# Will this change to a Trainium2 kernel pass its check?

The kernel runs 3 model parts in a row (siglip, confl, internlm) on the 8 cores of one Trainium2 chip. It is written with Tile and Bass and kept as a source tree under src/, which a build step joins into one file. The check builds it, runs it in the instruction-level simulator with the race detector on, and compares the outputs with a reference. The source before the change passes.

## The change

~~~diff
--- a/src/common/exchange.py
+++ b/src/common/exchange.py
@@ -3,7 +3,6 @@
     return nc.gpsimd.remote_dma_broadcast_einops(out, src, remote_sem=sem, local_sem=s.sent, repeat="R p f -> S p R f")
 def scatter(nc, s, out, src, sem):
     return nc.gpsimd.remote_dma_broadcast_einops(out, src, remote_sem=sem, local_sem=s.sent, rearrange="R (S i) u f -> S (R i) u f")
-def credit(nc, s, sem, *bufs):
-    i = nc.gpsimd.remote_sem_update_broadcast(sem, s.sent, release=list(bufs))
-    assert i.ins.remote_sem_inc() == ARRIVE, i.ins.remote_sem_inc()
+def prepare(nc, s):
+    nc.gpsimd.remote_sem_update_broadcast(s.hello, s.sent, release=[])
 
--- a/src/common/sems.py
+++ b/src/common/sems.py
@@ -1,12 +1,12 @@
 LOCAL = """zero up_pe up_act dn_pe dn_act dn_dve at_s at_m at_e at_r at_p at_t
-at_c at_v at_x con_pool con_dve col_act fin fin1 fin2 fin3 pw_in
+at_c at_v at_x con_pool con_dve col_dve fin fin1 fin2 fin3 pw_in
 vec_in1 vec_in2 vec_in3 qk_pe qk_dve qk_act v_pe
 v_act v_dve res_pe h1_act h1_dve vec_in cst_dve vec_pe vec_dve rot_pe rot_dve
 rot_act tab_pe tab_dve norm_in row_in glu_pe glu_act glu_dve cv_pe cv_dve cv_tr
 cv_act sent norm_in2 kt_pe kt_act il_pe il_dve il_act il_sq fold_dve il_fold
 fold_pe fold_w fold_k hand_pe y_dve""".split()
 HALVES = ["own_pe", "own_dve", "own_act", "res_in"]
-REMOTE = ["gat0", "gat1", "sct00", "sct01", "sct10", "sct11", "conv", "yout0", "yout1", "yout2", "last", "free"]
+REMOTE = ["gat0", "gat1", "sct00", "sct01", "sct10", "sct11", "conv", "yout0", "yout1", "yout2", "last", "free", "hello"]
 class Sems:
     def __init__(self, tc):
         for n in LOCAL:
--- a/src/confl/plan.py
+++ b/src/confl/plan.py
@@ -39,7 +39,7 @@
 def norm_rows(nc, s, ins, rows):
     for i, n in enumerate(NORM):
         for j in range(2):
-            nc.gpsimd.dma_start(out=rows[2 * i + j, :], in_=ins["confl_" + ("g_", "b_")[j] + n]).then_inc(s.row_in, 16)
+            nc.sync.dma_start(out=rows[2 * i + j, :], in_=ins["confl_" + ("g_", "b_")[j] + n]).then_inc(s.row_in, 16)
 def norms(nc, a, s, rows):
     nc.sync.wait_ge(s.row_in, 160)
     for g in range(4):
--- a/src/prologue.py
+++ b/src/prologue.py
@@ -1,4 +1,4 @@
-from src.common import consts, vectors
+from src.common import consts, exchange, vectors
 from src.common.exchange import ARRIVE
 from src.confl import plan as cplan
 from src.internlm import plan as iplan
@@ -11,7 +11,7 @@
     vectors.load(nc.sync, vs, a["rowS"], s.vec_in, slice(splan.FIRST))
     splan.load(nc, a, stream, ins)
     consts.make(nc, a, s)
-    qkv.clear(nc, a, s)
+    exchange.prepare(nc, s)
     cplan.vectors(vc, vt, ins)
     iplan.vectors(vc, vt, ins)
     cplan.vectors_pid(vc, ins, pid)
@@ -22,15 +22,15 @@
     nc.tensor.wait_ge(s.con_dve, 1)
     ps = a.f32(7, vs.w)
     vectors.columns(nc, a, vs, a["rowS"], ps, (s.vec_in, 16 * splan.FIRST), s.vec_pe, slice(0, 18))
-    nc.scalar.wait_ge(s.vec_pe, 1)
-    nc.scalar.copy(a["biasA"][:, :], ps[:, 0:9])
-    nc.scalar.copy(a["gainA"][:, :], ps[:, 9:18]).then_inc(s.col_act, 1)
+    nc.vector.wait_ge(s.vec_pe, 1)
+    nc.vector.tensor_copy(a["biasA"][:, :], ps[:, 0:9])
+    nc.vector.tensor_copy(a["gainA"][:, :], ps[:, 9:18]).then_inc(s.col_dve, 1)
     return pid
 def weights(nc, a, s, stream, ins, rows):
-    splan.load_rows(nc, a, s, stream, ins)
     cplan.norm_rows(nc, s, ins, rows)
     nc.sync.wait_ge(s.gat[1], ARRIVE)
     splan.load_rest(nc, a, s, stream, ins)
+    splan.load_rows(nc, a, s, stream, ins)
     cplan.load(nc, a, stream, ins)
     cplan.norms(nc, a, s, rows)
 def later(nc, a, s, stream, ins):
@@ -64,7 +64,7 @@
     iplan.values(nc, a, stream, ins, 6, 8)
 def columns(nc, a, s, vs, vt, vc):
     ps = a.f32(7, vs.w)
-    nc.tensor.wait_ge(s.col_act, 1)
+    nc.tensor.wait_ge(s.col_dve, 1)
     vectors.columns(nc, a, vs, a["rowS"], ps, (s.vec_in1, 16 * (len(vs.loads) - splan.FIRST)), s.vec_pe, slice(18, None))
     vectors.keep(nc, ps, a["vecS"][:, 0 : vs.w], (s.vec_pe, 2), s.vec_dve)
     for i, (vec, row, sem, out) in enumerate(((vt, "rowT", s.vec_in3, "taps"), (vc, "rowC", s.vec_in2, "vecC"))):
--- a/src/schedule.py
+++ b/src/schedule.py
@@ -175,7 +175,8 @@
         nc.scalar.wait_ge(s.yout2, 16 * 4)
         nc.scalar.wait_ge(s.il_dve, 13)
         nc.scalar.nop().then_inc(s.fin3, 1)
-        nc.gpsimd.wait_ge(s.sent, 16 * (24 + 14 + 16 + 4 + 4))
+        nc.gpsimd.wait_ge(s.sent, 16 * (1 + 24 + 14 + 16 + 4 + 4))
+        nc.gpsimd.wait_ge(s.hello, 16)
         nc.gpsimd.wait_ge(s.last, 16 * 4)
         nc.gpsimd.nop().then_inc(s.fin2, 1)
     for i in (0, 2, 1):
--- a/src/siglip/plan.py
+++ b/src/siglip/plan.py
@@ -15,13 +15,13 @@
 def load(nc, a, stream, ins):
     g = lambda n: ins[f"siglip_{n}"]
     for i, n in enumerate(("w_q", "w_k", "w_v")):
-        stream.load(nc.sync, WQ + i, a["sw_qkv"][:, i, :, :], rows(g(n), 9))
+        stream.load(nc.scalar, WQ + i, a["sw_qkv"][:, i, :, :], rows(g(n), 9))
 def load_rows(nc, a, s, stream, ins):
     g = lambda n: ins[f"siglip_{n}"]
     for i, n in ((BO, "b_o"), (BD, "b_down")):
         stream.load(nc.sync, i, a["brow"][:, i - BO, :], g(n).rearrange("(g w) -> g w", g=4))
     for i, n in enumerate(("g_m", "b_m")):
-        spread(nc.gpsimd, a["normS"][:, i, :], g(n), s.norm_in)
+        spread(nc.sync, a["normS"][:, i, :], g(n), s.norm_in)
 def load_rest(nc, a, s, stream, ins):
     g = lambda n: ins[f"siglip_{n}"]
     put = lambda i, out, in_: stream.load(nc.sync, i, out, in_)
--- a/src/siglip/qkv.py
+++ b/src/siglip/qkv.py
@@ -7,14 +7,13 @@
 ACT = mybir.ActivationFunctionType
 BANKS = (4, 7, 5, 6)
 def clear(nc, a, s):
-    nc.gpsimd.wait_ge(s.con_pool, 1)
     for n in ("sw_o", "qT", "kT", "mixT"):
         x = nc.gpsimd.memset(a[n][64:128, :, :], 0.0)
     x.then_inc(s.zero, 1)
 FOLD = 3
 def fold(nc, a, s, stream, part):
     t, w, ps, bias = nc.tensor, a["sw_qkv"], a.f32(FOLD, 6), a["biasA"]
-    t.wait_ge(s.col_act, 1)
+    t.wait_ge(s.col_dve, 1)
     t.wait_ge(*stream.at(plan.WQ + part))
     for hd in range(HEADS):
         out = ps[0:DH, 2 * part + hd : 2 * part + hd + 1]
@@ -22,12 +21,11 @@
             x = t.matmul(out, w[:, part, c, hd * DH : hd * DH + DH], bias[:, c : c + 1], start=c == 0, stop=c == K - 1, skip_group_check=True)
     part == 2 and x.then_inc(s.fold_pe, 1)
 def scale(nc, a, s, stream, i):
-    nc.vector.wait_ge(s.col_act, 1)
     nc.vector.wait_ge(*stream.at(plan.WQ + i))
     gain = a["gainA"][:, :].unsqueeze(2).broadcast_to([128, K, QKV])
     nc.vector.tensor_tensor(a["sg_qkv"][:, i, :, :], a["sw_qkv"][:, i, :, :], gain, ALU.mult).then_inc(s.fold_w, 1)
 def scale_k(nc, a, s, stream):
-    nc.scalar.wait_ge(s.col_act, 1)
+    nc.scalar.wait_ge(s.col_dve, 1)
     nc.scalar.wait_ge(*stream.at(plan.WK))
     for c in range(K):
         x = nc.scalar.activation(a["sg_qkv"][:, 1, c, :], a["sw_qkv"][:, 1, c, :], ACT.Copy, scale=a["gainA"][:, c : c + 1])
--- a/src/siglip/start.py
+++ b/src/siglip/start.py
@@ -11,6 +11,7 @@
         entry.settle(nc, a, s, h)
         own.launch(nc, a, s, h, -1, W, h == 0)
         qkv.scale(nc, a, s, stream, 2 * h)
+    qkv.clear(nc, a, s)
     qkv.scale_k(nc, a, s, stream)
     for part in range(3):
         qkv.fold(nc, a, s, stream, part)
~~~

## Review

The diff moves qkv.clear out of the setup in src/prologue.py, drops its con_pool wait, and turns col_act into col_dve. In what order do the setup calls, the column copies, weights and the later column loads issue?

~~~text
$ cat -n src/prologue.py | sed -n '1,80p'
1	from src.common import consts, vectors
2	from src.common.exchange import ARRIVE
3	from src.confl import plan as cplan
4	from src.internlm import plan as iplan
5	from src.siglip import entry, qkv
6	from src.siglip import plan as splan
7	def first(nc, a, s, stream, ins, vs, vc, vt):
8	    pid = nc.scalar.partition_id()
9	    entry.load(nc, a, s, ins, pid)
10	    splan.vectors(vs, ins)
11	    vectors.load(nc.sync, vs, a["rowS"], s.vec_in, slice(splan.FIRST))
12	    splan.load(nc, a, stream, ins)
13	    consts.make(nc, a, s)
14	    qkv.clear(nc, a, s)
15	    cplan.vectors(vc, vt, ins)
16	    iplan.vectors(vc, vt, ins)
17	    cplan.vectors_pid(vc, ins, pid)
18	    vectors.load(nc.sync, vs, a["rowS"], s.vec_in1, slice(splan.FIRST, None))
19	    vectors.load(nc.sync, vt, a["rowT"], s.vec_in3)
20	    vectors.load(nc.sync, vc, a["rowC"], s.vec_in2, slice(-cplan.PIDS))
21	    vectors.load(nc.scalar, vc, a["rowC"], s.vec_in2, slice(-cplan.PIDS, None))
22	    nc.tensor.wait_ge(s.con_dve, 1)
23	    ps = a.f32(7, vs.w)
24	    vectors.columns(nc, a, vs, a["rowS"], ps, (s.vec_in, 16 * splan.FIRST), s.vec_pe, slice(0, 18))
25	    nc.scalar.wait_ge(s.vec_pe, 1)
26	    nc.scalar.copy(a["biasA"][:, :], ps[:, 0:9])
27	    nc.scalar.copy(a["gainA"][:, :], ps[:, 9:18]).then_inc(s.col_act, 1)
28	    return pid
29	def weights(nc, a, s, stream, ins, rows):
30	    splan.load_rows(nc, a, s, stream, ins)
31	    cplan.norm_rows(nc, s, ins, rows)
32	    nc.sync.wait_ge(s.gat[1], ARRIVE)
33	    splan.load_rest(nc, a, s, stream, ins)
34	    cplan.load(nc, a, stream, ins)
35	    cplan.norms(nc, a, s, rows)
36	def later(nc, a, s, stream, ins):
37	    wait = lambda sem, n: nc.sync.wait_ge(sem, ARRIVE * n)
38	    nc.sync.wait_ge(s.vec_pe, 4)
39	    wait(s.gat[1], 2)
40	    iplan.keys(nc, a, stream, ins, range(1))
41	    wait(s.sct[0][1], 2)
42	    iplan.keys(nc, a, stream, ins, range(1, 4))
43	    wait(s.sct[1][1], 2)
44	    iplan.values(nc, a, stream, ins, 0, 2)
45	    wait(s.sct[0][1], 3)
46	    iplan.keys(nc, a, stream, ins, range(4, 6))
47	    wait(s.sct[1][1], 3)
48	    iplan.values(nc, a, stream, ins, 2, 3)
49	    iplan.keys(nc, a, stream, ins, range(6, 7))
50	    wait(s.gat[1], 4)
51	    iplan.values(nc, a, stream, ins, 4, 6)
52	    cplan.load_last(nc, a, stream, ins, cplan.F2UP)
53	    wait(s.sct[1][1], 4)
54	    cplan.load_last(nc, a, stream, ins, cplan.F2DOWN)
55	    wait(s.gat[1], 5)
56	    iplan.weights(nc, a, stream, ins, range(1))
57	    iplan.keys(nc, a, stream, ins, range(7, 8))
58	    wait(s.conv, 1)
59	    iplan.weights(nc, a, stream, ins, range(1, 3))
60	    wait(s.sct[1][1], 5)
61	    iplan.last(nc, a, stream, ins)
62	    wait(s.sct[1][1], 6)
63	    iplan.values(nc, a, stream, ins, 3, 4)
64	    iplan.values(nc, a, stream, ins, 6, 8)
65	def columns(nc, a, s, vs, vt, vc):
66	    ps = a.f32(7, vs.w)
67	    nc.tensor.wait_ge(s.col_act, 1)
68	    vectors.columns(nc, a, vs, a["rowS"], ps, (s.vec_in1, 16 * (len(vs.loads) - splan.FIRST)), s.vec_pe, slice(18, None))
69	    vectors.keep(nc, ps, a["vecS"][:, 0 : vs.w], (s.vec_pe, 2), s.vec_dve)
70	    for i, (vec, row, sem, out) in enumerate(((vt, "rowT", s.vec_in3, "taps"), (vc, "rowC", s.vec_in2, "vecC"))):
71	        ps = a.f32((2, 4)[i], vec.w)
72	        vectors.columns(nc, a, vec, a[row], ps, (sem, 16 * len(vec.loads)), s.vec_pe)
73	        vectors.keep(nc, ps, a[out][:, 0 : vec.w], (s.vec_pe, 3 + i), s.vec_dve)
74	    for eng in (nc.scalar, nc.vector, nc.tensor):
75	        eng.wait_ge(s.vec_dve, 3)
~~~

The lines put clear at 14, columns at 22 to 27, weights at 29 to 35 with the gat[1] wait at 32; engines inside the called functions were not shown. Following the names in the diff: where in src/ are col_act, zero, con_pool, credit, hello, sent, norm_in, row_in, brow, BO and BD used?

~~~text
$ grep -rnE 'col_act|s\.zero|con_pool|credit|hello|s\.sent|norm_in|row_in|brow|\bBO\b|\bBD\b|norm_rows|fin2|clear\(|s\.free|normS|prologue\.' src
src/prologue.py:14:    qkv.clear(nc, a, s)
src/prologue.py:27:    nc.scalar.copy(a["gainA"][:, :], ps[:, 9:18]).then_inc(s.col_act, 1)
src/prologue.py:31:    cplan.norm_rows(nc, s, ins, rows)
src/prologue.py:67:    nc.tensor.wait_ge(s.col_act, 1)
src/schedule.py:43:    cqkv.clear(nc, a, s)
src/schedule.py:162:    done = {(s.fin, 1): [full[0][:, :]], (s.fin1, 1): [full[2][:, :]], (s.fin3, 1): [full[1][:, :]], (s.fin2, 1): a.listed(None, range(8)) + [norms[:, :]]}
src/schedule.py:164:        pid = prologue.first(nc, a, s, stream, ins, vs, vc, vt)
src/schedule.py:165:        start.run(nc, a, s, stream, a["vecS"][:, vs.col["b_q"] :], lambda: prologue.columns(nc, a, s, vs, vt, vc))
src/schedule.py:166:        prologue.weights(nc, a, s, stream, ins, norms[:, :])
src/schedule.py:167:        prologue.later(nc, a, s, stream, ins)
src/schedule.py:178:        nc.gpsimd.wait_ge(s.sent, 16 * (24 + 14 + 16 + 4 + 4))
src/schedule.py:180:        nc.gpsimd.nop().then_inc(s.fin2, 1)
src/internlm/mix.py:34:    sem, rounds = ((s.sct[1][0], 7), (s.sct[1][1], 7), (s.conv, 2), (s.free, 1))[n]
src/common/outputs.py:6:        nc.gpsimd.remote_dma_broadcast_einops(out, part, remote_sem=sem, local_sem=s.sent, repeat="R u i w -> S R u i w")
src/common/outputs.py:9:    nc.gpsimd.remote_dma_broadcast_einops(every, part, remote_sem=sem, local_sem=s.sent, repeat="R q i w -> S (R i) q w")
src/common/consts.py:9:    p.affine_select(ident[:, :], ident[:, :], [[-1, 128]], ALU.is_equal, 0.0, base=0, channel_multiplier=1).then_inc(s.con_pool, 1)
src/common/consts.py:12:    v.wait_ge(s.con_pool, 1)
src/common/plan.py:18:                ("vecC", F, 128, 64), ("taps", F, 128, 17), ("brow", BF, 4, 8, 288), ("qkvb", F, 128, 6))
src/common/plan.py:44:    yield chain(86272, 94464, ("normS", BF, 128, 2, 288), ("normL", BF, 128, 10, 256))
src/common/own.py:22:    t.matmul(ps, ones(a, h, k)[1][:, :], a["brow"][:, BIAS[k], 0:W], start=not direct, stop=False, skip_group_check=True)
src/common/exchange.py:3:    return nc.gpsimd.remote_dma_broadcast_einops(out, src, remote_sem=sem, local_sem=s.sent, repeat="R p f -> S p R f")
src/common/exchange.py:5:    return nc.gpsimd.remote_dma_broadcast_einops(out, src, remote_sem=sem, local_sem=s.sent, rearrange="R (S i) u f -> S (R i) u f")
src/common/exchange.py:6:def credit(nc, s, sem, *bufs):
src/common/exchange.py:7:    i = nc.gpsimd.remote_sem_update_broadcast(sem, s.sent, release=list(bufs))
src/common/sems.py:2:at_c at_v at_x con_pool con_dve col_act fin fin1 fin2 fin3 pw_in
src/common/sems.py:5:rot_act tab_pe tab_dve norm_in row_in glu_pe glu_act glu_dve cv_pe cv_dve cv_tr
src/common/sems.py:6:cv_act sent norm_in2 kt_pe kt_act il_pe il_dve il_act il_sq fold_dve il_fold
src/confl/tables.py:35:    nc.vector.wait_ge(s.norm_in2, 64)
src/confl/plan.py:22:    row = lambda n: put(ROW[n][0], a["brow"][:, ROW[n][1], 0:256], g(n).rearrange("(g w) -> g w", g=4))
src/confl/plan.py:39:def norm_rows(nc, s, ins, rows):
src/confl/plan.py:42:            nc.gpsimd.dma_start(out=rows[2 * i + j, :], in_=ins["confl_" + ("g_", "b_")[j] + n]).then_inc(s.row_in, 16)
src/confl/plan.py:44:    nc.sync.wait_ge(s.row_in, 160)
src/confl/plan.py:47:        nc.sync.dma_start(out=a["normL"][32 * g : 32 * g + 32, :, :], in_=src).then_inc(s.norm_in2, 16)
src/confl/qkv.py:38:def clear(nc, a, s):
src/siglip/chain.py:9:    own.normalize(nc, a, s, h, 0, W, EPS, a["normS"][:, 0, :], a["normS"][:, 1, :])
src/siglip/attn.py:11:    for load in (plan.BO, plan.BD):
src/siglip/attn.py:13:    nc.vector.wait_ge(s.norm_in, 128)
src/siglip/plan.py:3:WQ, WK, WV, BO, BD, UP, DOWN, DOWN_T, WO = range(9)
src/siglip/plan.py:21:    for i, n in ((BO, "b_o"), (BD, "b_down")):
src/siglip/plan.py:22:        stream.load(nc.sync, i, a["brow"][:, i - BO, :], g(n).rearrange("(g w) -> g w", g=4))
(49 lines in all)
~~~

credit is defined at src/common/exchange.py:6; nine of 49 lines were cut off, so its callers are unsettled. norm_in is waited for at src/siglip/attn.py:13, and BO and BD stand at line 11. Which lines of src/siglip wait for or set col_act, zero, con_pool, fold_w, fold_pe and the streams?

~~~text
$ grep -rnE 'wait_ge|then_inc|dma_start|spread|partition_broadcast|def ' src/siglip
src/siglip/ff.py:6:def up(nc, a, s, stream, h, bias, hooks):
src/siglip/ff.py:10:def down(nc, a, s, stream, h, hooks):
src/siglip/ff.py:13:    nc.tensor.wait_ge(*stream.at(plan.DOWN_T))
src/siglip/chain.py:3:def collect(nc, a, s, h):
src/siglip/chain.py:7:def settle(nc, a, s, h):
src/siglip/start.py:5:def run(nc, a, s, stream, cols, finish):
src/siglip/attn.py:4:def run(nc, a, s, stream):
src/siglip/attn.py:10:        nc.tensor.wait_ge(sem, 2)
src/siglip/attn.py:12:        nc.tensor.wait_ge(*stream.at(load))
src/siglip/attn.py:13:    nc.vector.wait_ge(s.norm_in, 128)
src/siglip/attn.py:18:def project(nc, a, s, stream, h):
src/siglip/plan.py:1:from src.common.vectors import spread
src/siglip/plan.py:5:def vectors(vec, ins):
src/siglip/plan.py:13:def rows(w, k):
src/siglip/plan.py:15:def load(nc, a, stream, ins):
src/siglip/plan.py:19:def load_rows(nc, a, s, stream, ins):
src/siglip/plan.py:24:        spread(nc.gpsimd, a["normS"][:, i, :], g(n), s.norm_in)
src/siglip/plan.py:25:def load_rest(nc, a, s, stream, ins):
src/siglip/plan.py:31:    nc.sync.wait_ge(s.zero, 1)
src/siglip/qkv.py:9:def clear(nc, a, s):
src/siglip/qkv.py:10:    nc.gpsimd.wait_ge(s.con_pool, 1)
src/siglip/qkv.py:13:    x.then_inc(s.zero, 1)
src/siglip/qkv.py:15:def fold(nc, a, s, stream, part):
src/siglip/qkv.py:17:    t.wait_ge(s.col_act, 1)
src/siglip/qkv.py:18:    t.wait_ge(*stream.at(plan.WQ + part))
src/siglip/qkv.py:23:    part == 2 and x.then_inc(s.fold_pe, 1)
src/siglip/qkv.py:24:def scale(nc, a, s, stream, i):
src/siglip/qkv.py:25:    nc.vector.wait_ge(s.col_act, 1)
src/siglip/qkv.py:26:    nc.vector.wait_ge(*stream.at(plan.WQ + i))
src/siglip/qkv.py:28:    nc.vector.tensor_tensor(a["sg_qkv"][:, i, :, :], a["sw_qkv"][:, i, :, :], gain, ALU.mult).then_inc(s.fold_w, 1)
src/siglip/qkv.py:29:def scale_k(nc, a, s, stream):
src/siglip/qkv.py:30:    nc.scalar.wait_ge(s.col_act, 1)
src/siglip/qkv.py:31:    nc.scalar.wait_ge(*stream.at(plan.WK))
src/siglip/qkv.py:34:    x.then_inc(s.fold_k, 1)
src/siglip/qkv.py:35:def biases(nc, a, s, cols):
src/siglip/qkv.py:36:    nc.vector.wait_ge(s.fold_pe, 1)
src/siglip/qkv.py:37:    nc.vector.tensor_tensor(a["qkvb"][0:DH, :], a.f32(FOLD, 6)[0:DH, :], cols[0:DH, 0:6], ALU.add).then_inc(s.fold_dve, 1)
src/siglip/qkv.py:38:def keys(nc, a, s, h):
src/siglip/qkv.py:40:    t.wait_ge(s.gat[h], ARRIVE)
src/siglip/qkv.py:43:        t.wait_ge(*((s.fold_w, 1), (s.fold_k, 1))[i])
(68 lines in all)
~~~

The grep over src/ pointed to src/siglip/attn.py:11 and 13 as places where BO, BD and norm_in are used. Which engines wait for those three loads?

~~~text
$ cat -n src/siglip/attn.py | sed -n '1,60p'
1	from src.common import attention, mlp
2	from src.siglip import chain, plan
3	from src.siglip.config import D, DH
4	def run(nc, a, s, stream):
5	    q = lambda hd, t: a["qT"][:, hd, t * 128 : t * 128 + 128]
6	    k = lambda hd: a["kT"][:, hd, :]
7	    v = lambda c, hd: a["V"][:, c, hd * DH : hd * DH + DH]
8	    mix = lambda hd, h: a["mixT"][0:DH, hd, h * 256 : h * 256 + 256]
9	    for sem in (s.qk_dve, s.qk_act, s.v_act, s.v_dve):
10	        nc.tensor.wait_ge(sem, 2)
11	    for load in (plan.BO, plan.BD):
12	        nc.tensor.wait_ge(*stream.at(load))
13	    nc.vector.wait_ge(s.norm_in, 128)
14	    half0 = project(nc, a, s, stream, 0)
15	    attention.run(nc, a, s, 0, q, k, v, mix, lambda hd: a["qkvb"][0:DH, 4 + hd : 5 + hd], DH, 0, 5, {8: half0[0:3], 9: half0[3:6]})
16	    mlp.down(project(nc, a, s, stream, 1), {})
17	    chain.collect(nc, a, s, 0)
18	def project(nc, a, s, stream, h):
19	    lhs = lambda m, u: a["mixT"][:, m, h * 256 + u * 128 : h * 256 + u * 128 + 128]
20	    ready = [(s.at_x, 2 * h + 1), (s.at_x, 2 * h + 2)]
21	    return mlp.steps(nc, a, s, h, (6 * h, 2 * h, 4 * h), D, lhs, [128, 128], a["sw_o"], ready, stream.at(plan.WO), (1, 2, 4, 5))
~~~

The attn.py lines show nc.tensor waiting for qk_dve, qk_act, v_act and v_dve to reach 2 each and then for BO and BD, and nc.vector waiting for norm_in 128; gat[1] was not in them. spread, imported in src/siglip/plan.py:1, now runs on nc.sync. Which DMAs does it emit, with which increments, and what do columns and load do?

~~~text
$ cat -n src/common/vectors.py | sed -n '1,60p'
1	class Vectors:
2	    def __init__(self):
3	        self.n, self.w, self.col, self.loads, self.cuts = 0, 0, {}, [], []
4	    def add(self, name, ap, k=1, blocks=1, starts=(0,)):
5	        n = ap.shape[0]
6	        self.col[name] = self.w
7	        self.loads.append((self.n, n, ap))
8	        for b in range(blocks):
9	            m = n // blocks
10	            for c in range(k):
11	                self.cuts += [(self.w, self.n + b * m + c, m // k, k, p) for p in starts]
12	                self.w += 1
13	        self.n += n
14	def load(eng, vec, row, sem, part=slice(None)):
15	    for lo, n, ap in vec.loads[part]:
16	        eng.dma_start(out=row[:, lo : lo + n], in_=ap.rearrange("(r n) -> r n", r=1)).then_inc(sem, 16)
17	def columns(nc, a, vec, row, ps, loaded, sem, part=slice(None)):
18	    t, one = nc.tensor, a["ident"][0:1, 0:1]
19	    if not part.start:
20	        t.matmul(ps, a["ident"][:, :], a["sel"][:, 0, 16:17].broadcast_to([128, vec.w]), start=True, stop=True, skip_group_check=True)
21	    t.wait_ge(*loaded)
22	    for w, lo, n, k, p in vec.cuts[part]:
23	        x = t.matmul(ps[p : p + n, w : w + 1], row[:, lo : lo + (n - 1) * k + 1 : k], one, start=True, stop=True, skip_group_check=True)
24	    x.then_inc(sem, 1)
25	def keep(nc, ps, out, ready, sem):
26	    nc.vector.wait_ge(*ready)
27	    nc.vector.tensor_copy(out, ps).then_inc(sem, 1)
28	def spread(eng, out, ap, sem):
29	    W = out.shape[1]
30	    for g in range(4):
31	        row = ap[g * W : g * W + W].rearrange("(r w) -> r w", r=1)
32	        eng.dma_start(out=out[32 * g : 32 * g + 32, :], in_=row.broadcast_to([32, W])).then_inc(sem, 16)
~~~

spread emits four DMAs of 16 each, so two vectors give 2 × 4 × 16 = 128 in norm_in, the count attn.py:13 asks. The grep showed zero set at src/siglip/qkv.py:13 and waited for at src/siglip/plan.py:31. Do the writers of qT and kT in qkv.py, after the moved clear, also wait for zero?

~~~text
$ cat -n src/siglip/qkv.py | sed -n '1,80p'
1	from concourse import mybir
2	from src.common import tokens
3	from src.common.exchange import ARRIVE
4	from src.siglip import plan
5	from src.siglip.config import DH, HEADS, K, QKV, SCALE
6	ALU = mybir.AluOpType
7	ACT = mybir.ActivationFunctionType
8	BANKS = (4, 7, 5, 6)
9	def clear(nc, a, s):
10	    nc.gpsimd.wait_ge(s.con_pool, 1)
11	    for n in ("sw_o", "qT", "kT", "mixT"):
12	        x = nc.gpsimd.memset(a[n][64:128, :, :], 0.0)
13	    x.then_inc(s.zero, 1)
14	FOLD = 3
15	def fold(nc, a, s, stream, part):
16	    t, w, ps, bias = nc.tensor, a["sw_qkv"], a.f32(FOLD, 6), a["biasA"]
17	    t.wait_ge(s.col_act, 1)
18	    t.wait_ge(*stream.at(plan.WQ + part))
19	    for hd in range(HEADS):
20	        out = ps[0:DH, 2 * part + hd : 2 * part + hd + 1]
21	        for c in range(K):
22	            x = t.matmul(out, w[:, part, c, hd * DH : hd * DH + DH], bias[:, c : c + 1], start=c == 0, stop=c == K - 1, skip_group_check=True)
23	    part == 2 and x.then_inc(s.fold_pe, 1)
24	def scale(nc, a, s, stream, i):
25	    nc.vector.wait_ge(s.col_act, 1)
26	    nc.vector.wait_ge(*stream.at(plan.WQ + i))
27	    gain = a["gainA"][:, :].unsqueeze(2).broadcast_to([128, K, QKV])
28	    nc.vector.tensor_tensor(a["sg_qkv"][:, i, :, :], a["sw_qkv"][:, i, :, :], gain, ALU.mult).then_inc(s.fold_w, 1)
29	def scale_k(nc, a, s, stream):
30	    nc.scalar.wait_ge(s.col_act, 1)
31	    nc.scalar.wait_ge(*stream.at(plan.WK))
32	    for c in range(K):
33	        x = nc.scalar.activation(a["sg_qkv"][:, 1, c, :], a["sw_qkv"][:, 1, c, :], ACT.Copy, scale=a["gainA"][:, c : c + 1])
34	    x.then_inc(s.fold_k, 1)
35	def biases(nc, a, s, cols):
36	    nc.vector.wait_ge(s.fold_pe, 1)
37	    nc.vector.tensor_tensor(a["qkvb"][0:DH, :], a.f32(FOLD, 6)[0:DH, :], cols[0:DH, 0:6], ALU.add).then_inc(s.fold_dve, 1)
38	def keys(nc, a, s, h):
39	    t, hall, w = nc.tensor, a[f"hall{h}"], a["sg_qkv"]
40	    t.wait_ge(s.gat[h], ARRIVE)
41	    for g in range(4):
42	        i, hd = g // 2, g % 2
43	        t.wait_ge(*((s.fold_w, 1), (s.fold_k, 1))[i])
44	        if g == 3 and h == 0:
45	            t.wait_ge(s.own_dve[1], 2)
46	        ps = a.f32(BANKS[g])[0:DH, h * 256 : h * 256 + 256]
47	        for c in range(K):
48	            x = t.matmul(ps, w[:, i, c, hd * DH : hd * DH + DH], tokens.half(hall, c), start=c == 0, stop=c == K - 1, skip_group_check=True)
49	        x.then_inc(s.qk_pe, 1)
50	def keep(nc, a, s):
51	    nc.vector.wait_ge(s.fold_dve, 1)
52	    for eng in (nc.vector, nc.scalar, nc.tensor):
53	        eng.wait_ge(s.zero, 1)
54	    for g in range(4):
55	        i, hd = g // 2, g % 2
56	        ps, b = a.f32(BANKS[g])[0:DH, :], a["qkvb"][0:DH, g : g + 1]
57	        if i:
58	            nc.scalar.wait_ge(s.fold_dve, 1)
59	            nc.scalar.wait_ge(s.qk_pe, 5 + g)
60	            nc.scalar.activation(a["kT"][0:DH, hd, :], ps, ACT.Identity, bias=b).then_inc(s.qk_act, 1)
61	        else:
62	            nc.vector.wait_ge(s.qk_pe, 5 + g)
63	            nc.vector.tensor_scalar(a["qT"][0:DH, hd, :], ps, b, SCALE, ALU.add, ALU.mult).then_inc(s.qk_dve, 1)
64	def order(nc, a, s, h):
65	    eng, sem = ((nc.scalar, s.h1_act), (nc.vector, s.h1_dve))[h]
66	    out = a["h1"][:, :, h * 256 : h * 256 + 256].rearrange("p c (u r i) -> p c u r i", u=2, r=8)
67	    src = a[f"hall{h}"][:, :, :].rearrange("p r (c u i) -> p c u r i", u=2, i=16)
68	    eng.wait_ge(s.gat[h], ARRIVE)
69	    (eng.tensor_copy if h else eng.copy)(out, src).then_inc(sem, 1)
70	def values(nc, a, s):
71	    t, h1, w = nc.tensor, a["h1"], a["sg_qkv"]
72	    t.wait_ge(s.fold_w, 2)
73	    t.wait_ge(s.fold_dve, 1)
74	    for u in range(4):
75	        ps = a.f32((u + 2) % 4, QKV)
76	        u % 2 or t.wait_ge(s.h1_dve if u else s.h1_act, 1)
77	        for c in range(K):
78	            x = t.matmul(ps, h1[:, c, u * 128 : u * 128 + 128], w[:, 2, c, :], start=c == 0, stop=c == K - 1)
79	        x.then_inc(s.v_pe, 1)
80	        eng, sem = ((nc.scalar, s.v_act), (nc.vector, s.v_dve))[u % 2]
~~~

Yes: qkv.py:52-53 makes nc.vector, nc.scalar and nc.tensor wait for zero before the qT and kT writes. Lines 36-37 and 51 make nc.vector wait for its own fold_dve, yet scale loses line 25, whose gainA copy moves to nc.vector. What stands between them in src/siglip/start.py, where the last hunk moves clear?

~~~text
$ cat -n src/siglip/start.py | sed -n '1,40p'
1	from src.common import own
2	from src.common.warm import warm
3	from src.siglip import entry, qkv
4	from src.siglip.config import W
5	def run(nc, a, s, stream, cols, finish):
6	    for h in range(2):
7	        entry.statistics(nc, a, s, h)
8	    for h in range(2):
9	        own.average(nc, a, s, h, -1)
10	    for h in range(2):
11	        entry.settle(nc, a, s, h)
12	        own.launch(nc, a, s, h, -1, W, h == 0)
13	        qkv.scale(nc, a, s, stream, 2 * h)
14	    qkv.scale_k(nc, a, s, stream)
15	    for part in range(3):
16	        qkv.fold(nc, a, s, stream, part)
17	    finish()
18	    entry.residual(nc, a)
19	    qkv.biases(nc, a, s, cols)
20	    warm(nc, a, 4, 2)
21	    for h in range(2):
22	        qkv.keys(nc, a, s, h)
23	        qkv.order(nc, a, s, h)
24	    qkv.keep(nc, a, s)
25	    qkv.values(nc, a, s)
~~~

start.py:6-13 puts entry.statistics, own.average, entry.settle and own.launch on the path between the new gainA copy and scale; clear follows own.launch. The import at line 1 leads to own.py. Do average and launch make nc.vector wait for a later increment of its own, and what do they leave ahead of clear on nc.gpsimd?

~~~text
$ cat -n src/common/own.py | sed -n '1,75p'
1	from concourse import mybir
2	from src.common import exchange
3	from src.common.exchange import ARRIVE
4	from src.common.rsqrt import rsqrt
5	ALU = mybir.AluOpType
6	BANK = 5
7	BIAS = (0, 1, 4, 5, 6, 7)
8	DIRECT = ((3, 4), (2, 3, 4, 5))
9	HALVED = (2, 5)
10	def place(a, h, k, W):
11	    return a.f32(BANK + h, W) if k in DIRECT[h] else a["xown"][:, h, 0:W]
12	def ones(a, h, k):
13	    return (a["selh"], a["selgh"]) if k in DIRECT[h] and k in HALVED else (a["sel"], a["selg"])
14	def stat(a, h):
15	    return a.bank[BANK + h][:, 500:502]
16	def seed(nc, a, s, h, k, W):
17	    t, ps, direct = nc.tensor, a.f32(BANK + h, W), k in DIRECT[h]
18	    t.wait_ge(s.own_dve[h], 2 * k + 2)
19	    t.wait_ge(s.own_act[h], sum(j < k for j in DIRECT[h]))
20	    if direct:
21	        t.matmul(ps, a["ident32"][:, :], a["xown"][:, h, 0:W], start=True, stop=False, skip_group_check=True)
22	    t.matmul(ps, ones(a, h, k)[1][:, :], a["brow"][:, BIAS[k], 0:W], start=not direct, stop=False, skip_group_check=True)
23	def total(nc, a, s, h, k, W):
24	    t, ps, recv, sel = nc.tensor, a.f32(BANK + h, W), a[f"recv{h}"], ones(a, h, k)[0]
25	    for u in range(2):
26	        t.wait_ge(s.sct[h][u], ARRIVE * (k + 1))
27	        for g in range(4):
28	            i = t.matmul(ps[32 * g : 32 * g + 32, :], sel[:, u, :], recv[:, u, g * W : g * W + W], start=False, stop=u == 1, skip_group_check=True)
29	    i.then_inc(s.own_pe[h], 1)
30	def add(nc, a, s, h, k, W, factor):
31	    v, x = nc.vector, a["xown"][:, h, 0:W]
32	    v.drain()
33	    v.wait_ge(s.own_pe[h], 2 * k + 2)
34	    if k not in DIRECT[h]:
35	        v.scalar_tensor_tensor(x, a.f32(BANK + h, W), factor, x, ALU.mult, ALU.add)
36	        v.drain()
37	def update(nc, a, s, h, k, W, factor=1.0):
38	    add(nc, a, s, h, k, W, factor)
39	    rows(nc, a, s, h, place(a, h, k, W))
40	def rows(nc, a, s, h, x):
41	    v, st, mv = nc.vector, a["st"][:, h, :], a["mv"][:, h, :]
42	    v.bn_stats(st, x)
43	    v.drain()
44	    v.bn_aggr(mv, st)
45	    v.drain()
46	    v.scalar_tensor_tensor(mv[:, 1:2], mv[:, 0:1], mv[:, 0:1], mv[:, 1:2], ALU.mult, ALU.add).then_inc(s.own_dve[h], 1)
47	def average(nc, a, s, h, k):
48	    nc.tensor.wait_ge(s.own_dve[h], 2 * k + 3)
49	    nc.tensor.matmul(stat(a, h), a["gsum"][:, :], a["mv"][:, h, :], start=True, stop=True, skip_group_check=True).then_inc(s.own_pe[h], 1)
50	def moments(nc, a, s, h, k, eps):
51	    v, ps, tot = nc.vector, stat(a, h), a["tot"][:, h, :]
52	    v.wait_ge(s.own_pe[h], 2 * k + 3)
53	    v.tensor_scalar(tot[:, 1:2], ps[:, 1:2], eps, None, ALU.add)
54	    v.drain()
55	    v.scalar_tensor_tensor(tot[:, 2:3], ps[:, 0:1], ps[:, 0:1], tot[:, 1:2], ALU.mult, ALU.subtract)
56	    return ps[:, 0:1], rsqrt(v, tot[:, 2:3], a["nw"][:, h, :, 0:1])
57	def normalize(nc, a, s, h, k, W, eps, gain, bias):
58	    v, xn, tmp = nc.vector, a[f"xn{h}"][:, 0:W], a[f"tmp{h}"][:, 0:W]
59	    mean, r = moments(nc, a, s, h, k, eps)
60	    v.scalar_tensor_tensor(tmp, place(a, h, k, W), mean, gain, ALU.subtract, ALU.mult)
61	    v.drain()
62	    v.scalar_tensor_tensor(xn, tmp, r, bias, ALU.mult, ALU.add)
63	    turn(nc, a, s, h, W)
64	def turn(nc, a, s, h, W):
65	    v, xn, K = nc.vector, a[f"xn{h}"][:, 0:W], W // 32
66	    v.drain()
67	    v.transpose(a[f"hsend{h}"][:, 0:W].rearrange("p (c t) -> p c t", c=K), xn.rearrange("p (q c) -> p c q", c=K)).then_inc(s.own_dve[h], 1)
68	def save(nc, a, s, h, k, W):
69	    nc.scalar.wait_ge(s.own_dve[h], 2 * k + 4)
70	    nc.scalar.copy(a["xown"][:, h, 0:W], place(a, h, k, W)).then_inc(s.own_act[h], 1)
71	def launch(nc, a, s, h, k, W, hold=True):
72	    nc.gpsimd.wait_ge(s.own_dve[h], 2 * k + 4)
73	    exchange.gather(nc, s, a[f"hall{h}"][:, :, 0:W], a[f"hsend{h}"][:, 0:W], s.gat[h])
74	    if hold:
75	        nc.gpsimd.wait_ge(s.gat[h], ARRIVE * (k + 2))
~~~

own.py:66 shows a v.drain in turn, 54 one in moments and 61 one in normalize; whether entry.settle calls them stays open. Launch leaves the gather at 73 and a gat hold at 75 ahead of clear. The grep placed brow and normS in src/common/plan.py:18 and 44: who shares bytes with sw_o, qT, kT, mixT, gainA and normS there?

~~~text
$ cat -n src/common/plan.py | sed -n '1,80p'
1	from concourse import mybir
2	BF, F = mybir.dt.bfloat16, mybir.dt.float32
3	SLAB = 208896
4	def chain(o, end, *items):
5	    out = {}
6	    for name, dtype, *shape in items:
7	        n = 4 if dtype == F else 2
8	        for s in shape[1:]:
9	            n *= s
10	        out[name] = (o, shape, dtype)
11	        o += -(-n // 32) * 32
12	    assert o <= end, (items[0][0], o, end)
13	    return out
14	def constants():
15	    yield chain(0, 2176, ("ident", BF, 128, 128), ("sel", BF, 128, 2, 32), ("gsum", F, 128, 128), ("selg", BF, 4, 128),
16	                ("perm", BF, 128, 128), ("fold", F, 128, 32), ("ident32", F, 128, 128), ("junk", F, 128, 8), ("ones", F, 128, 1))
17	    yield chain(2176, 11072, ("biasA", BF, 128, 9), ("gainA", F, 128, 9), ("vecS", F, 128, 64),
18	                ("vecC", F, 128, 64), ("taps", F, 128, 17), ("brow", BF, 4, 8, 288), ("qkvb", F, 128, 6))
19	def owner():
20	    both = lambda name, dtype, n: ((name + "0", dtype, 128, n), (name + "1", dtype, 128, n))
21	    yield chain(11072, 22528, ("xown", F, 128, 2, 288), *both("xn", BF, 288), *both("tmp", F, 288),
22	                *both("hsend", BF, 288), ("st", F, 128, 2, 6), ("mv", F, 128, 2, 2), ("tot", F, 128, 2, 4), ("nw", F, 128, 2, 2, 4),
23	                *both("y0_", BF, 288), *both("y1_", BF, 256), ("y2", BF, 128, 256),
24	                ("selh", BF, 128, 2, 32), ("selgh", BF, 4, 128))
25	def exchange():
26	    both = lambda name, *shape: ((name + "0", BF, *shape), (name + "1", BF, *shape))
27	    yield chain(22528, 55296, *both("hall", 128, 8, 288), *both("part", 128, 2, 1152), *both("recv", 128, 2, 1152), *both("hid", 128, 5, 256))
28	    yield chain(50176, 55296, ("y2all", BF, 128, 8, 256))
29	    yield chain(31744, 40960, ("h1", BF, 128, 9, 512))
30	    yield chain(50176, 55296, ("x64", BF, 64, 1152))
31	def scratch():
32	    yield chain(55296, 67776, ("qT", BF, 128, 2, 512), ("kT", BF, 128, 2, 512), ("V", BF, 128, 4, 144), ("P", BF, 128, 3, 512),
33	                ("PT", BF, 128, 2, 512), ("mixT", BF, 128, 2, 512), ("sm", F, 128, 4, 4))
34	    yield chain(55296, 67776, ("rowS", BF, 1, 5632))
35	    yield chain(67776, 86272, ("cs", BF, 128, 2, 4, 32), ("cexp", BF, 128, 8, 128), ("cosT", BF, 128, 512), ("sinT", BF, 128, 512),
36	                ("swap", BF, 128, 128), ("diag", BF, 128, 15, 128), ("uT", BF, 128, 526), ("qraw", BF, 128, 512), ("kraw", BF, 128, 512),
37	                ("vraw", BF, 128, 2, 256), ("rt", F, 128, 2, 256), ("sig", F, 128, 2, 256), ("cst", F, 128, 4, 6), ("cmv", F, 128, 4, 2),
38	                ("csq", F, 128, 2, 4), ("ctot", F, 128, 2, 4), ("cstall", F, 128, 8, 8), ("cn", BF, 128, 4, 128))
39	    yield chain(68288, 70336, ("inverse", BF, 128, 3, 128))
40	    yield chain(67776, 86272, ("it1", F, 128, 256), ("it2", F, 128, 128), ("rot", F, 128, 128), ("prod", F, 128, 256), ("vT", BF, 128, 128),
41	                ("vN", BF, 128, 128), ("qI", BF, 128, 128, 2), ("sT", F, 128, 256), ("im", F, 128, 4), ("isum", F, 128, 8),
42	                ("iP", F, 128, 2, 128), ("iPb", BF, 128, 2, 128), ("idiag", BF, 128, 2, 128), ("iPT", BF, 128, 128, 2), ("mixI", BF, 128, 256))
43	def weights():
44	    yield chain(86272, 94464, ("normS", BF, 128, 2, 288), ("normL", BF, 128, 10, 256))
45	    yield chain(94880, 128480, ("sw_qkv", BF, 128, 3, 9, 144), ("sw_o", BF, 128, 2, 1152), ("sw_up", BF, 128, 9, 538), ("sw_down", BF, 128, 5, 1152))
46	    yield chain(94464, 102656, ("v0", BF, 128, 32, 128))
47	    yield chain(102656, 110848, ("v1", BF, 128, 32, 128))
48	    yield chain(112096, 128480, ("v2", BF, 128, 32, 128), ("v3", BF, 128, 32, 128))
49	    yield chain(128480, 175584, ("cw_f1up", BF, 128, 8, 512), ("cw_f1down", BF, 128, 4, 1024), ("cw_qkv", BF, 128, 3, 8, 128), ("cw_o", BF, 128, 1, 1024),
50	                ("cw_pw1", BF, 128, 2, 8, 128), ("cw_pw2", BF, 128, 1, 1024), ("cw_f2up", BF, 128, 8, 512), ("cw_f2down", BF, 128, 4, 1024))
51	    yield chain(128480, 144864, ("iw_qkv", BF, 128, 16, 512))
52	    yield chain(144864, 153056, ("iw_o", BF, 128, 2, 2048))
53	    yield chain(175584, SLAB, ("kTc", BF, 128, 128, 128))
54	    yield chain(191968, 208352, ("rowT", BF, 1, 2048), ("sg_qkv", BF, 128, 3, 9, 144))
55	    yield chain(175584, 191968, ("rowC", BF, 1, 4096))
56	def tables():
57	    for part in (constants, owner, exchange, scratch, weights):
58	        yield from part()
~~~

plan.py:32-34 puts rowS over qT, kT and mixT, but rowS has one partition and clear writes partitions 64 to 127; sw_o follows sw_qkv at 45, gainA and normS are apart. load_rows moves and WQ changes queue: how do Stream and Sems assign counts, what is ARRIVE, and who waits on sent?

~~~text
$ grep -rnE 'class S|self\.(sem|sems|n|at|done|count|marks|ready)\b|def (at|load)\(self|setattr|alloc_sem|ARRIVE =|wait_ge\(s\.sent|credit\(|Stream\(|return self|eng\.dma_start|def settle|def statistics|def residual' src
src/schedule.py:157:    s, stream = Sems(tc), Stream(tc)
src/schedule.py:178:        nc.gpsimd.wait_ge(s.sent, 16 * (24 + 14 + 16 + 4 + 4))
src/common/outputs.py:12:    eng.dma_start(out=view(out), in_=view(full))
src/common/arena.py:23:        return self.t[name]
src/common/arena.py:25:        return self.bank[i][:, 0:n]
src/common/arena.py:27:        return self.bank[i][:, :].bitcast(BF16)[:, 0:n]
src/common/stream.py:2:class Stream:
src/common/stream.py:4:        self.ring, self.place = [tc.alloc_semaphore(f"load{i}") for i in range(RING)], {}
src/common/stream.py:5:    def at(self, key):
src/common/stream.py:7:        return self.ring[i % RING], 16 * (i // RING + 1)
src/common/stream.py:8:    def load(self, eng, key, out, in_):
src/common/stream.py:13:        eng.dma_start(out=out, in_=in_).then_inc(self.ring[i % RING], 16)
src/common/vectors.py:3:        self.n, self.w, self.col, self.loads, self.cuts = 0, 0, {}, [], []
src/common/vectors.py:7:        self.loads.append((self.n, n, ap))
src/common/vectors.py:11:                self.cuts += [(self.w, self.n + b * m + c, m // k, k, p) for p in starts]
src/common/vectors.py:13:        self.n += n
src/common/vectors.py:16:        eng.dma_start(out=row[:, lo : lo + n], in_=ap.rearrange("(r n) -> r n", r=1)).then_inc(sem, 16)
src/common/vectors.py:32:        eng.dma_start(out=out[32 * g : 32 * g + 32, :], in_=row.broadcast_to([32, W])).then_inc(sem, 16)
src/common/exchange.py:1:ARRIVE = 16
src/common/exchange.py:6:def credit(nc, s, sem, *bufs):
src/common/sems.py:10:class Sems:
src/common/sems.py:13:            setattr(self, n, tc.alloc_semaphore(n))
src/common/sems.py:15:            setattr(self, n, [tc.alloc_semaphore(f"{n}{h}") for h in range(2)])
src/common/sems.py:17:            setattr(self, n, tc.alloc_semaphore(n, fresh=True))
src/confl/chain.py:25:def settle(nc, a, s, h, k, n):
src/build.py:72:            return self.name, self.prefix + name
src/siglip/chain.py:7:def settle(nc, a, s, h):
src/siglip/entry.py:9:def statistics(nc, a, s, h):
src/siglip/entry.py:17:def settle(nc, a, s, h):
src/siglip/entry.py:23:def residual(nc, a):
~~~

Stream takes a ring semaphore by place, i % RING with count 16 × (i // RING + 1); ARRIVE is 16; the sent wait at src/schedule.py:178 is the only one in that list. What does load do before reusing a ring semaphore, and does entry.settle call own.turn or own.moments?

~~~text
$ grep -rnE 'RING|self\.(place|ring)\b|wait_ge\(self|own\.(turn|moments|rows)\(|if i\b|\bi = (self|len)|nc\.sync\.(wait_ge|drain)|eng\.(wait_ge\(\*|drain)' src
src/prologue.py:32:    nc.sync.wait_ge(s.gat[1], ARRIVE)
src/prologue.py:37:    wait = lambda sem, n: nc.sync.wait_ge(sem, ARRIVE * n)
src/prologue.py:38:    nc.sync.wait_ge(s.vec_pe, 4)
src/schedule.py:143:    own.rows(nc, a, s, 0, own.place(a, 0, 5, 256))
src/schedule.py:144:    nc.sync.wait_ge(s.yout0, 16 * 8)
src/schedule.py:145:    nc.sync.wait_ge(s.il_pe, 8)
src/common/stream.py:1:RING = 16
src/common/stream.py:4:        self.ring, self.place = [tc.alloc_semaphore(f"load{i}") for i in range(RING)], {}
src/common/stream.py:6:        i = self.place[key]
src/common/stream.py:7:        return self.ring[i % RING], 16 * (i // RING + 1)
src/common/stream.py:9:        assert key not in self.place, key
src/common/stream.py:10:        i = self.place[key] = len(self.place)
src/common/stream.py:11:        if i >= RING:
src/common/stream.py:12:            eng.wait_ge(self.ring[i % RING], 16 * (i // RING))
src/common/stream.py:13:        eng.dma_start(out=out, in_=in_).then_inc(self.ring[i % RING], 16)
src/common/attention.py:28:        eng.drain()
src/common/attention.py:70:        if i + 1 < COMBOS:
src/common/attention.py:72:        if i < COMBOS:
src/common/attention.py:74:        if i == 6:
src/common/attention.py:77:        if i + 3 < COMBOS:
src/common/attention.py:82:        if i > 1:
src/common/attention.py:84:            if i > COMBOS - 1:
src/common/attention.py:86:        if i < COMBOS:
src/confl/chain.py:22:    own.rows(nc, a, s, h, x[:, 0:W])
src/confl/chain.py:30:    mean, r = own.moments(nc, a, s, h, k, EPS)
src/confl/tables.py:12:            v.tensor_scalar(e[:, :, 0, :], src, -1.0 if i else 1.0, None, ALU.mult)
src/confl/plan.py:44:    nc.sync.wait_ge(s.row_in, 160)
src/confl/qkv.py:22:        if i < 2:
src/confl/qkv.py:24:            raw = a["qraw"] if i == 0 else a["kraw"]
src/confl/qkv.py:25:            v.tensor_scalar(raw[:, cols], a.f32(ACC[i], 256), vec("b_k" if i else "b_q"), 1.0 if i else SCALE, ALU.add, ALU.mult).then_inc(s.rot_dve, 1)
src/confl/qkv.py:51:        if i:
src/siglip/plan.py:31:    nc.sync.wait_ge(s.zero, 1)
src/siglip/qkv.py:57:        if i:
src/siglip/entry.py:16:    own.rows(nc, a, s, h, a.f32(h, W))
src/siglip/entry.py:19:    mean, r = own.moments(nc, a, s, h, -1, EPS)
src/siglip/entry.py:22:    own.turn(nc, a, s, h, W)
~~~

stream.py:11-12 waits before reuse from place 16 on, and entry.py:19 and 22 reach drains in moments and turn. That list shows zero at siglip/plan.py:31 as the sync wait inside load_rest. From the diff: what does remote_sem_update_broadcast do with an empty release, and by how much does it raise hello and sent?

~~~text
$ grep -rnE 'def remote_sem|remote_sem_inc|remote_sem_update|release: |if release|in release|release or|local_sem.*(16|inc)|_inc_remote' lib/concourse
(library or docs, not printed)
~~~

The grep pointed to bass.py:788-790 and to integration.py:415-427 under custom_comms, where a loop of broadcast updates is followed by one wait on the local semaphore, which counts one broadcast increment for each update. It did not show how an empty release is treated, so that stays open.

## Verdict

1. The change moves clear and load_rows, puts the norm_rows loads on nc.sync, the sw_qkv loads on nc.scalar and the column copies on nc.vector, and adds hello.
2. Lost wait in scale weighs most: qkv.py:25 ordered gainA. Now copy and read share nc.vector; entry.py:19 and 22 call moments and turn, with drains at own.py:54 and 66 between them. Closed.
3. Late clear: qkv.py:52-53 waits for zero before the qT and kT writes, siglip/plan.py:31 before its later loads. rowS shares addresses, but has one partition (common/plan.py:34), while clear starts at 64. Closed.
4. Cycle: clear follows the gathers and the gat hold (own.py:72-75). load_rows follows prologue.py:32 and the zero wait; the listed nc.sync waits show none on attention, which waits for BO and BD at attn.py:11-12. Closed.
5. Counts: norm_in is 2 × 4 × 16 = 128 (vectors.py:31-32, attn.py:13). Stream places follow load order, and stream.py:11-12 guards reuse. Closed.
6. Bank 7: the tensor engine waits for col_dve before further columns, replacing col_act. Closed.
7. hello: the old assert in credit gives ARRIVE, 16 (exchange.py:1), matching the final wait; sent gains one term, and the list showed one sent wait. Empty release and the exact local increment were not read: open, weighed as likely harmless.

Forecast: passes.

## The check

~~~text
tile_stack_siglip_confl_internlm.py: 41 modules, 1491 lines
Relative error of output 0 in the simulator: 3.646e-03
Relative error of output 1 in the simulator: 4.963e-03
Relative error of output 2 in the simulator: 6.477e-03
1 passed
~~~

## What the pass rests on

The check passed, so the empty release did no harm. The late clear now rests most on the zero waits at src/siglip/qkv.py:52-53, read earlier. Whether memset from partition 64 overlaps the qT and kT writes depends on DH, imported there from src/siglip/config.py: what is DH, and who else names zero?

~~~text
$ grep -rnE 'DH, |DH =|s\.zero\b|HEADS =|QKV =' src/siglip
src/siglip/config.py:2:DH, HEADS, QKV = 72, 2, 144
src/siglip/attn.py:8:    mix = lambda hd, h: a["mixT"][0:DH, hd, h * 256 : h * 256 + 256]
src/siglip/attn.py:15:    attention.run(nc, a, s, 0, q, k, v, mix, lambda hd: a["qkvb"][0:DH, 4 + hd : 5 + hd], DH, 0, 5, {8: half0[0:3], 9: half0[3:6]})
src/siglip/plan.py:31:    nc.sync.wait_ge(s.zero, 1)
src/siglip/plan.py:32:    put(WO, a["sw_o"][0:DH, :, :], g("w_o").rearrange("(h p) n -> p h n", p=DH))
src/siglip/qkv.py:5:from src.siglip.config import DH, HEADS, K, QKV, SCALE
src/siglip/qkv.py:12:    x.then_inc(s.zero, 1)
src/siglip/qkv.py:19:        out = ps[0:DH, 2 * part + hd : 2 * part + hd + 1]
src/siglip/qkv.py:35:    nc.vector.tensor_tensor(a["qkvb"][0:DH, :], a.f32(FOLD, 6)[0:DH, :], cols[0:DH, 0:6], ALU.add).then_inc(s.fold_dve, 1)
src/siglip/qkv.py:44:        ps = a.f32(BANKS[g])[0:DH, h * 256 : h * 256 + 256]
src/siglip/qkv.py:51:        eng.wait_ge(s.zero, 1)
src/siglip/qkv.py:54:        ps, b = a.f32(BANKS[g])[0:DH, :], a["qkvb"][0:DH, g : g + 1]
src/siglip/qkv.py:58:            nc.scalar.activation(a["kT"][0:DH, hd, :], ps, ACT.Identity, bias=b).then_inc(s.qk_act, 1)
src/siglip/qkv.py:61:            nc.vector.tensor_scalar(a["qT"][0:DH, hd, :], ps, b, SCALE, ALU.add, ALU.mult).then_inc(s.qk_dve, 1)
~~~

DH is 72, so the qT and kT writes of partitions 0 to 71 share partitions 64 to 71 with clear. In src/siglip, zero is waited for at qkv.py:50-51 and plan.py:31. The question is whether the kernel still has an order between memset and those writes with lines 50-51 gone.

The zero wait in qkv.keep holds nc.vector, nc.scalar and nc.tensor until nc.gpsimd has cleared partitions 64 to 127 of qT and kT. DH is 72, so the later writes share partitions 64 to 71 with the clear. The change issues the clear after the gathers, so arrival of gat does not show that it is done. The waits of nc.tensor for BO and BD and of nc.vector for norm_in at attn.py:11-13 stand in attn.run, not in keep. Without the zero wait the detector should report a race.

~~~diff
--- a/src/siglip/qkv.py
+++ b/src/siglip/qkv.py
@@ -47,8 +47,6 @@
         x.then_inc(s.qk_pe, 1)
 def keep(nc, a, s):
     nc.vector.wait_ge(s.fold_dve, 1)
-    for eng in (nc.vector, nc.scalar, nc.tensor):
-        eng.wait_ge(s.zero, 1)
     for g in range(4):
         i, hd = g // 2, g % 2
         ps, b = a.f32(BANKS[g])[0:DH, :], a["qkvb"][0:DH, g : g + 1]
~~~

The build should succeed, and the race detector should raise RaceCondition in the run between the nc.gpsimd memset of qT or kT and the nc.vector or nc.scalar write of the same tile in qkv.keep.

~~~text
tile_stack_siglip_confl_internlm.py: 41 modules, 1489 lines
E   concourse.bass_interp.WorkerRaceCondition: Worker process crashed during simulation: 1 (exit code 1), 2 (exit code 1), 3 (exit code 1), 4 (exit code 1), 5 (exit code 1), 6 (exit code 1), 7 (exit code 1), 8 (exit code 1)
E   Worker 1 raised bass_rust.RaceCondition: Single-core race (core 0)
E   WRITE(timed_kernel/qT_139) without proper synchronization with prior op WRITE(timed_kernel/qT_139) which is Pool instruction #9, but this WRITE is only synchronized with Pool instructions through #7.
E   Prior Instruction I-355 :  PL Memset out=[dt.bfloat16@timed_kernel/qT_139_set+65536:[[1024, 64], [1, 1024]]] mode=Const constant=0  layer=timed_kernel
E   Current Instruction I-602 : DVE TensorScalarPtr wait:S[qk_pe]>=5 out=[dt.bfloat16@timed_kernel/qT_139_set:[[1024, 72], [1, 512]]] in=[dt.float32@bank4_set:[[512, 72], [1, 512]], dt.float32@timed_kernel/qkvb_109_set:[[6, 72], [1, 1]], 0.11785113] op0=AluOpType.add reverse0=False op1=AluOpType.mult reverse1=False apply_transpose=False is_tensor_scalar_addr=False is_scalar_tensor_tensor=False is_tensor_tensor_scan=False negate_second_output=False  update:S[qk_dve]++1 layer=timed_kernel
E   Prior WRITE AP: PhysicalAccessPattern(ap=[[1024, 64], [1, 1024]], offset=65536, dtype=dt.bfloat16, dynamic_ap_info=None, memref='timed_kernel/qT_139', memsetref='timed_kernel/qT_139_set', shape_register=None, bass_ap=None)
E   Current WRITE AP: PhysicalAccessPattern(ap=[[1024, 72], [1, 512]], offset=0, dtype=dt.bfloat16, dynamic_ap_info=None, memref='timed_kernel/qT_139', memsetref='timed_kernel/qT_139_set', shape_register=None, bass_ap=None)
E   Shadow view of prior WRITE:413
E   Shadow view of current WRITE:462
E   Prior Instruction Traceback:
E     File "test_sim_stack_siglip_confl_internlm.py", line 1161, in test_tile_stack_siglip_confl_internlm
E       _rtest()
E     File "test_sim_stack_siglip_confl_internlm.py", line 867, in test_tile_stack_siglip_confl_internlm
E       _ret = tile_stack_siglip_confl_internlm_kernel(tc, ins, outs)
E     File "src/main.py:6, in tile_stack_siglip_confl_internlm_kernel
E       schedule__run(tc, ins, outs)
E     File "src/schedule.py:165, in schedule__run
E       siglip_start__run(nc, a, s, stream, a["vecS"][:, vs.col["b_q"] :], lambda: prologue__columns(nc, a, s, vs, vt, vc))
E     File "src/siglip/start.py:14, in siglip_start__run
E       siglip_qkv__clear(nc, a, s)
E     File "src/siglip/qkv.py:11, in siglip_qkv__clear
E       x = nc.gpsimd.memset(a[n][64:128, :, :], 0.0)
E   Current Instruction Traceback:
E     File "test_sim_stack_siglip_confl_internlm.py", line 1161, in test_tile_stack_siglip_confl_internlm
E       _rtest()
E     File "test_sim_stack_siglip_confl_internlm.py", line 867, in test_tile_stack_siglip_confl_internlm
E       _ret = tile_stack_siglip_confl_internlm_kernel(tc, ins, outs)
E     File "src/main.py:6, in tile_stack_siglip_confl_internlm_kernel
E       schedule__run(tc, ins, outs)
E     File "src/schedule.py:165, in schedule__run
E       siglip_start__run(nc, a, s, stream, a["vecS"][:, vs.col["b_q"] :], lambda: prologue__columns(nc, a, s, vs, vt, vc))
E     File "src/siglip/start.py:25, in siglip_start__run
E       siglip_qkv__keep(nc, a, s)
E     File "src/siglip/qkv.py:59, in siglip_qkv__keep
E       nc.vector.tensor_scalar(a["qT"][0:siglip_config__DH, hd, :], ps, b, siglip_config__SCALE, siglip_qkv__ALU.add, siglip_qkv__ALU.mult).then_inc(s.qk_dve, 1)
E   caused by RuntimeError: in instruction I-602: OpDebugInfo(OpDebugInfoData { op_name: None, tensorizer_id: None, filename: Some("tile_stack_siglip_confl_internlm.py"), lineno: Some(450), bass_funcname: Some("siglip_qkv__keep"), kernel_name: Some("test_tile_stack_siglip_confl_internlm:timed_kernel"), 
E   (The other workers' errors are in this exception's `raised`, and on stderr.)
1 failed
~~~

## Why

In the changed kernel, qkv.clear follows both own.launch calls in src/siglip/start.py; its nc.gpsimd memsets cover partitions 64 to 127 of qT and kT. DH is 72, so the writes in qkv.keep share partitions 64 to 71 with them. The semaphore zero, raised by the last memset and awaited in keep, orders the two; with it the check passed. With that wait removed, worker 1 raised RaceCondition on qT: the nc.vector write was synchronized with Pool instructions only through #7, while the memset was #9. The runs do not isolate the other edits, such as hello or the wait dropped from scale, and the try removed the wait from three engines at once. In these runs, qT's partial clear and overlapping write held with keep's zero wait, and the late clear raced without it.

Read before the verdict: src/prologue.py:1-80, src/siglip/attn.py:1-60, src/common/vectors.py:1-60, src/siglip/qkv.py:1-80, src/siglip/start.py:1-40, src/common/own.py:1-75, src/common/plan.py:1-80.
